# Will this change to a Trainium2 kernel pass its check?

The kernel runs 3 model parts in a row (gemma, jetmoe, whisper) on the 8 cores of one Trainium2 chip. It is written with Tile and Bass and kept as a source tree under src/, which a build step joins into one file. The check builds it, runs it in the instruction-level simulator with the race detector on, and compares the outputs with a reference. The source before the change passes.

## The change

~~~diff
--- a/src/common/ring.py
+++ b/src/common/ring.py
@@ -12,8 +12,8 @@
         self.n, self.pieces, self.slots = n, list(pieces), {}
         self.parts = [1] * len(self.pieces)
         self.used = {}
-    def feed(self, name, numbers, after=None, parts=1):
-        sync = self.nc.sync
+    def feed(self, name, numbers, after=None, parts=1, in_flight=None):
+        sync, issued = self.nc.sync, []
         with section(self.tc, name, after) as done:
             done(self.issued, 1, *(self.slots[slot] for slot in sorted({i % self.n for i in numbers})))
             sync.sem_inc(self.issued, 1)
@@ -24,12 +24,17 @@
                 dst, self.parts[i], width = self._place(i, shape), parts, shape[-1] // parts
                 for n in range(parts):
                     at = (slice(None),) * len(shape) + (ts(n, width),)
+                    if in_flight is not None and len(issued) >= in_flight:
+                        sync.wait_ge(*issued[-in_flight])
                     sync.dma_start(out=dst[at], in_=src[at]).then_inc(self.fed[i % self.n], 16)
+                    issued.append((self.fed[i % self.n], self._landed(i) - 16 * (parts - 1 - n)))
     def _place(self, i, shape):
         dst = self.slots[i % self.n][:, 0 : prod(shape)]
         return dst.rearrange("p (a d) -> p a d", a=shape[0]) if len(shape) == 2 else dst
     def wait(self, engine, i):
-        engine.wait_ge(self.fed[i % self.n], 16 * sum(self.parts[i % self.n : i + 1 : self.n]))
+        engine.wait_ge(self.fed[i % self.n], self._landed(i))
+    def _landed(self, i):
+        return 16 * sum(self.parts[i % self.n : i + 1 : self.n])
     def piece(self, i):
         self.used[i % self.n] = self.slots[i % self.n]
         return self.slots[i % self.n]
--- a/src/jetmoe/body.py
+++ b/src/jetmoe/body.py
@@ -23,7 +23,7 @@
 def preload(k, function):
     k.nc.scalar.preload_act_table(dict(silu=AF.Silu)[function])
 STAGES = dict(
-    preload=preload, resume=lambda k: k.resume(), squares=sum_squares, transpose=transpose_tile, gather=gather_tile, take=evacuate_tile, half=evacuate_half,
+    preload=preload, squares=sum_squares, transpose=transpose_tile, gather=gather_tile, take=evacuate_tile, half=evacuate_half,
     norms=norm_scales, prepare_scales=slot_scales_prepare, gathered=evacuate_gathered,
     products=shared_products, activate=shared_activate, turn=shared_turn, load_slots=load_slots_in_use,
 )
@@ -32,7 +32,7 @@
         "squares:0 transpose:0 gather:0 take:0",
         "transpose:1 gather:1 half:1:0:act half:1:1:dve squares:1 preload:silu",
         "products:0",
-        """norms:0:2 products:1 activate:0 activate:1 resume squares:2 transpose:2 gather:2 take:2 norms:2:3 turn:0
+        """norms:0:2 products:1 activate:0 activate:1 squares:2 transpose:2 gather:2 take:2 norms:2:3 turn:0
         products:2 activate:2 turn:1""",
     )
     play(k, order[step], STAGES)
--- a/src/jetmoe/layer.py
+++ b/src/jetmoe/layer.py
@@ -12,7 +12,6 @@
         super().__init__(program, "jetmoe", out, REGIONS, BANKS)
         self.x, self.x_rows, self.x_own = None, x_rows, None
         self.ws = {}
-        self.resume = None
         self.beside = []
         self.p = Pipeline(self)
         self.ring = Ring(program, RING, weight_pieces(self.ins))
--- a/src/schedule.py
+++ b/src/schedule.py
@@ -66,9 +66,6 @@
             run(routing, 1)
     return between
 def beside_output(gemma, moe, routing):
-    def resume():
-        feed(moe, (9, 11, 12), after=gemma.ex_out.release(gemma.rows_out[NT - 1]))
-    moe.resume = resume
     def between(t):
         if t == 0:
             load_shared(moe, 0)
@@ -81,7 +78,7 @@
         elif t == NT - 1:
             gemma.free("hid")
             gemma.own_tile()
-            feed(moe, (3,), after=gemma.ex_out.release(gemma.parts[1]), parts=BESIDE)
+            feed(moe, (3, 9, 11, 12), after=gemma.ex_out.release(gemma.parts[1]), parts=BESIDE, in_flight=3)
             moe.x = gemma.next
             moe.x_own = gemma.own
             moe.input_tiles()
~~~

## Review

The diff moves the feed of pieces 9, 11 and 12 from a resume step in the jetmoe order into the feed of piece 3 in src/schedule.py and adds an in_flight wait to Ring.feed. This look reads the hunk of src/schedule.py and what surrounds it: which feeds and releases stand before the changed feed?

~~~text
$ cat -n src/schedule.py | sed -n '1,80p'
1	from src.common.hw import N_BANKS, P, POOL
2	from src.common.order import run
3	from src.gemma import body as gemma_body
4	from src.gemma.config import NT
5	from src.gemma.down import keep_own, sent_rows, store as store_rows
6	from src.gemma.layer import Gemma
7	from src.jetmoe import body as jetmoe_body
8	from src.jetmoe.combine import collect, store as store_moe
9	from src.jetmoe.config import AHEAD, LAST, TB
10	from src.jetmoe.dispatch import spare_columns
11	from src.jetmoe.layer import Jetmoe
12	from src.jetmoe.loads import load_gates, load_shared, load_shared_down
13	from src.jetmoe.plan import KEPT, LATE, LATE_BANKS
14	from src.jetmoe.route import route
15	from src.whisper import body as whisper_body
16	from src.whisper.config import D as TEXT_WIDTH, T as TEXT_TOKENS
17	from src.whisper.layer import Whisper
18	BESIDE = 8
19	def schedule(program):
20	    with program.tc.manual_schedule():
21	        gemma = Gemma(program, program.outs[0])
22	        gemma_body.prologue(gemma)
23	        gemma_body.attention(gemma)
24	        moe = Jetmoe(program, program.outs[1], gemma.own_rows)
25	        moe.beside = [sent_rows(gemma)]
26	        gemma_body.projection_and_norm(gemma)
27	        gemma_body.first_units(gemma)
28	        load_gates(moe)
29	        load_shared(moe, 1)
30	        feed(moe, range(4, 9))
31	        routing = route(moe)
32	        gemma_body.other_units(gemma, beside_units(moe, routing))
33	        gemma_body.output(gemma, beside_output(gemma, moe, routing))
34	        jetmoe_body.last_tile(moe)
35	        gemma.ex_out.settle()
36	        gemma.free("late", "rows", "sums", "pair", "x1_own", "next")
37	        jetmoe_body.connect(moe, [P, TEXT_WIDTH])
38	        jetmoe_body.shared_expert(moe)
39	        moe.free("ws", "ws_first", "more")
40	        keep_own(gemma)
41	        feed(moe, (10,), [10, *range(moe.ring.n, len(moe.ring.pieces))])
42	        moe.routed_tiles()
43	    jetmoe_body.routed_expert(moe)
44	    text = Whisper(program, program.outs[2], moe.following[0:TEXT_TOKENS, :])
45	    with program.tc.manual_schedule():
46	        jetmoe_body.down_and_sums(moe, lambda: (whisper_body.first_stages(text), store_rows(gemma)))
47	        gemma.map.close()
48	        moe.map.let_go(*(bank for bank in range(N_BANKS) if bank not in LATE_BANKS))
49	        moe.free(*(region for region in moe.map.regions if region not in (*LATE, *KEPT)))
50	        whisper_body.token_path(
51	            text, moe.handed, lambda: jetmoe_body.finish_last(moe),
52	            [lambda: collect(moe, AHEAD), lambda: collect(moe, (LAST,))],
53	            [lambda: store_moe(moe, AHEAD), lambda: store_moe(moe, (LAST,))],
54	        )
55	def feed(moe, slots, pieces=None, **how):
56	    moe.slots(*slots)
57	    moe.ring.feed(f"ring{slots[0]}", pieces or slots, **how)
58	def beside_units(moe, routing):
59	    def between(n):
60	        if n == NT:
61	            moe.program.rank(POOL)
62	        elif n == 2 * NT:
63	            feed(moe, (0,))
64	            load_shared_down(moe)
65	        elif n > 2 * NT:
66	            run(routing, 1)
67	    return between
68	def beside_output(gemma, moe, routing):
69	    def resume():
70	        feed(moe, (9, 11, 12), after=gemma.ex_out.release(gemma.rows_out[NT - 1]))
71	    moe.resume = resume
72	    def between(t):
73	        if t == 0:
74	            load_shared(moe, 0)
75	            feed(moe, (1, 2))
76	            run(routing, 1)
77	        elif t == 1:
78	            gemma.free("got0")
79	            feed(moe, (13,), parts=BESIDE)
80	            run(routing)
~~~

Lines 55 to 57 show that feed first calls moe.slots and then Ring.feed; line 70 had pieces 9, 11 and 12 wait on the release of gemma.rows_out[NT - 1]. Taken from the diff's hunk in src/common/ring.py: how do feed, section, the issued and fed semaphores and wait fit together, and what clears or decrements a count?

~~~text
$ cat -n src/common/ring.py | sed -n '1,60p'
1	from math import prod
2	from typing import NamedTuple
3	from src.common.hw import ts
4	from src.common.sync import section
5	class Piece(NamedTuple):
6	    src: object
7	    shape: tuple
8	class Ring:
9	    def __init__(self, program, n, pieces):
10	        self.tc, self.nc, sems = program.tc, program.nc, program.sems
11	        self.fed, self.freed, self.issued = sems.ring("fed", n), sems.get("freed"), sems.get("issued")
12	        self.n, self.pieces, self.slots = n, list(pieces), {}
13	        self.parts = [1] * len(self.pieces)
14	        self.used = {}
15	    def feed(self, name, numbers, after=None, parts=1):
16	        sync = self.nc.sync
17	        with section(self.tc, name, after) as done:
18	            done(self.issued, 1, *(self.slots[slot] for slot in sorted({i % self.n for i in numbers})))
19	            sync.sem_inc(self.issued, 1)
20	            for i in numbers:
21	                if i >= self.n:
22	                    sync.wait_ge(self.freed, i - self.n + 1)
23	                src, shape = self.pieces[i]
24	                dst, self.parts[i], width = self._place(i, shape), parts, shape[-1] // parts
25	                for n in range(parts):
26	                    at = (slice(None),) * len(shape) + (ts(n, width),)
27	                    sync.dma_start(out=dst[at], in_=src[at]).then_inc(self.fed[i % self.n], 16)
28	    def _place(self, i, shape):
29	        dst = self.slots[i % self.n][:, 0 : prod(shape)]
30	        return dst.rearrange("p (a d) -> p a d", a=shape[0]) if len(shape) == 2 else dst
31	    def wait(self, engine, i):
32	        engine.wait_ge(self.fed[i % self.n], 16 * sum(self.parts[i % self.n : i + 1 : self.n]))
33	    def piece(self, i):
34	        self.used[i % self.n] = self.slots[i % self.n]
35	        return self.slots[i % self.n]
36	    def read(self):
37	        used, self.used = list(self.used.values()), {}
38	        return used
39	    def has_later(self, i):
40	        return i + self.n < len(self.pieces)
41	    def last_pieces(self):
42	        return [i for i in range(len(self.pieces)) if not self.has_later(i)]
43	class Sums:
44	    def __init__(self, banks, spans, width, stride):
45	        self.banks, self.spans, self.width, self.stride = banks, spans, width, stride
46	    def find(self, n):
47	        return next((b, n - first) for b, (first, count) in enumerate(self.spans) if first <= n < first + count)
48	    def opens(self, n):
49	        return self.find(n)[1] == 0
50	    def completes(self, n):
51	        b, place = self.find(n)
52	        return place == self.spans[b][1] - 1
53	    def __getitem__(self, n):
54	        b, place = self.find(n)
55	        return self.banks[b][:, place * self.stride : place * self.stride + self.width]
56	    def all_of(self, b):
57	        columns = self.banks[b][:, 0 : self.spans[b][1] * self.stride]
58	        return columns.rearrange("p (a s) -> p a s", s=self.stride)[:, :, 0 : self.width]
59	def spans(count, per_bank):
60	    return [(first, min(per_bank, count - first)) for first in range(0, count, per_bank)]
~~~

Line 27 of src/common/ring.py lets each part add 16 to one semaphore, fed[i % n], and no clear stands in lines 1 to 60; section comes from src/common/sync.py. The new wait would ask for a partial count while up to three parts of one piece are outstanding. How do the docs treat waits on one semaphore with several DMAs in flight?

~~~text
$ grep -rnE '[Ss]emaphore.*(race|in flight|DMA|dma|order)|in.order|out of order|FIFO' docs
(library or docs, not printed)
~~~

That grep did not show the rule on partial counts; it pointed to docs/SKILL.md lines 57 and 58, which concern software DMAs on the pool engine. Which page says when a wait value that other increments could reach is reported as a semaphore race, and whether DMAs of one queue finish in issue order?

~~~text
$ grep -rnE '[Ss]emaphore race|sem(aphore)?[- ]rac|(complete|finish|land|retire)s? (in|out of) (issue |program |any )?order|same (queue|ring).{0,40}order|partial count|different increments' docs
(library or docs, not printed)
~~~

The docs grep showed only docs/trainium-docs/memories/02-psum.md line 210, on compute engine queues, so the docs lines did not show the rule. From the diff's new wait on fed[i % n]: does the simulator or race detector in the library state what it does with semaphore waits that several outstanding DMA increments can satisfy?

~~~text
$ grep -rnE '[Ss]emaphore.?[Rr]ace|sem_race|SemRace|race_detect|RaceDetect|racy' lib/concourse
(library or docs, not printed)
~~~

The library grep pointed to lib/concourse/race_detector.pyi, where line 42 declares SemaphoreRace and line 112 the detector. Hazards from the diff: a partial count on fed that any outstanding part can reach; overwrite of slots 9, 11 and 12 without the rows_out release; the sync queue blocked earlier; parts of 9, 11 and 12 changed for waiters. What does this file say of waits and increments?

~~~text
$ cat -n lib/concourse/race_detector.pyi | sed -n '20,99p'
(library or docs, not printed)
~~~

Lines 41 to 42 only name SemaphoreRace as an exception; they did not show the rule for outstanding increments, which stays open. From the dropped line after=gemma.ex_out.release(gemma.rows_out[NT - 1]) and moe.slots in feed: where are rows_out, parts, ex_out.release, the slots and their regions defined and used?

~~~text
$ grep -rnE 'ex_out|rows_out|def release|def slots|RING\b|"slots|slot[0-9{]|REGIONS|def section|\.parts\b|def free|def tile\(|in_flight|\.wait_ge\(' src
src/jetmoe/dispatch.py:48:    k.nc.vector.wait_ge(p.scales, 1)
src/jetmoe/down.py:25:                k.nc.tensor.wait_ge(p.upped, need)
src/jetmoe/down.py:38:    engine(k.nc, which).wait_ge(p.full[g], 1)
src/jetmoe/down.py:46:    nc.tensor.wait_ge(p.cut[g], len(CUT_BANKS[g]))
src/jetmoe/down.py:48:        nc.tensor.wait_ge(p.rows[g - 1], 2)
src/jetmoe/down.py:57:    engine(k.nc, which).wait_ge(p.turned[g], u + 1)
src/jetmoe/body.py:75:        k.nc.tensor.wait_ge(p.upped, N_BANKS)
src/jetmoe/body.py:103:        k.nc.gpsimd.wait_ge(k.ring.freed, SEND_BEHIND)
src/jetmoe/body.py:141:    k.free("slot0", "slot1", "slot2", "last")
src/jetmoe/body.py:154:    k.free(*(f"slot{i}" for i in range(k.ring.n)))
src/jetmoe/config.py:22:RING = 14
src/jetmoe/layer.py:6:    AHEAD, BATCHES, CAP, D, DSL, FSJ, FSL, HIDDEN, IN_SBUF, LAST, ND, NF, N_GROUPS, OWN, PIECE, RING, T, TB, TURNS, batch_width,
src/jetmoe/layer.py:9:from src.jetmoe.plan import BANKS, REGIONS
src/jetmoe/layer.py:12:        super().__init__(program, "jetmoe", out, REGIONS, BANKS)
src/jetmoe/layer.py:18:        self.ring = Ring(program, RING, weight_pieces(self.ins))
src/jetmoe/layer.py:21:    def slots(self, *numbers):
src/jetmoe/layer.py:22:        self.ring.slots |= {i: self.tile(f"slot{i}", f"ring{i}", [P, PIECE]) for i in numbers}
src/jetmoe/layer.py:59:        self.free("slot10", "hsT", "hT")
src/jetmoe/layer.py:63:        self.free("slot13")
src/jetmoe/overflow.py:48:    def tile(name, shape, dtype=BF16):
src/jetmoe/shared.py:20:        nc.vector.wait_ge(p.tile3, 1)
src/jetmoe/shared.py:31:        nc.tensor.wait_ge(p.tile3, 2)
src/jetmoe/shared.py:37:        nc.scalar.wait_ge(p.tile3, 3)
src/jetmoe/shared.py:59:        k.nc.tensor.wait_ge(p.sent, b - 1)
src/jetmoe/shared.py:68:        k.nc.scalar.wait_ge(p.summed, b + 1)
src/jetmoe/plan.py:3:REGIONS = dict(
src/jetmoe/plan.py:28:    slot0=area("H1", 2 * SLOT, SLOT),
src/jetmoe/plan.py:29:    slot1=area("C", 0, SLOT),
src/jetmoe/plan.py:30:    slot2=area("C", SLOT, SLOT),
src/jetmoe/plan.py:31:    slot3=area("D0", 0, SLOT),
src/jetmoe/plan.py:32:    slot4=area("D3", 0, SLOT),
src/jetmoe/plan.py:33:    slot5=area("D3", SLOT, SLOT),
src/jetmoe/plan.py:34:    slot6=area("H0", 0, SLOT),
src/jetmoe/plan.py:35:    slot7=area("H0", SLOT, SLOT),
src/jetmoe/plan.py:36:    slot8=area("H0", 2 * SLOT, SLOT),
src/jetmoe/plan.py:37:    slot9=area("D2", 0, SLOT),
src/jetmoe/plan.py:38:    slot10=area("D2", SLOT, SLOT),
src/jetmoe/plan.py:39:    slot11=area("E", 0, SLOT),
src/jetmoe/plan.py:40:    slot12=area("D0", SLOT, SLOT),
src/jetmoe/plan.py:41:    slot13=area("G", 0, SLOT),
(82 lines in all)
~~~

src/jetmoe/plan.py lines 31, 37, 39 and 40 place slot3 at the start of D0, slot12 behind it in D0, slot9 in D2 and slot11 in E; the ex_out lines lay beyond the shown 40. Narrowed to src/gemma: which gemma tiles lie in D0, D2 and E, when are they freed, and how are ex_out, rows_out and parts set?

~~~text
$ grep -rnE '"(D0|D2|E|D)"|ex_out|rows_out|\.parts\b|\.free\(|def own_tile|between\(' src/gemma
src/gemma/down.py:12:    k.ex_out.scatter_rows(k.x1_own[:], k.x1[:])
src/gemma/down.py:18:        part, at = k.parts[c // 4], c % 4
src/gemma/down.py:20:            k.ex_out.release(part)
src/gemma/down.py:28:            k.ex_out.scatter_blocks(k.got[t][first * OWN : (c + 1) * OWN], src, n)
src/gemma/down.py:38:        out=k.rows_out[t][:], in0=k.y2[:], in1=k.y2[:], scale=1.0 / D, scalar=0.0, op0=ALU.mult, op1=ALU.add,
src/gemma/down.py:50:    scaled_sum(nc, k.rows_out[t][:], k.y2[:], r[:, 5:6], k.x1_own[:, t, :])
src/gemma/down.py:51:    hand_over_blocks(k.ex_out, k.next[t][:], k.rows_out[t][:])
src/gemma/down.py:52:    k.stream.store((k.own_rows[ts(t, P), :], k.rows_out[t][:]))
src/gemma/body.py:77:    k.free("w0", "mix")
src/gemma/body.py:83:            k.free("w1")
src/gemma/body.py:84:        between(n)
src/gemma/body.py:88:    k.ex_out = open_exchange(k, [k.x1_own, *k.got, *k.next], 1 + sum(map(len, SENT)) + 2 * NT, 4, "c")
src/gemma/body.py:93:        between(t)
src/gemma/body.py:95:    between(NT)
src/gemma/body.py:97:    between(NT + 1)
src/gemma/body.py:99:    between(NT + 2)
src/gemma/layer.py:84:        self.free("wo")
src/gemma/layer.py:88:        self.free("h2", "w2", "wr", "mid")
src/gemma/layer.py:92:        self.parts = [tile("parts", f"part{h}", [P, D // 2]) for h in range(2)]
src/gemma/layer.py:95:        self.rows_out = [tile("rows", f"row_out{t}", [P, COLS]) for t in range(NT)]
src/gemma/layer.py:103:    def own_tile(self):
src/gemma/layer.py:104:        self.free(*(f"w_down{q}" for q in range(4)), "hid_last", "hid_end")
src/gemma/plan.py:6:    x=area("D0"),
src/gemma/plan.py:8:    w_in=area("D2"),
src/gemma/plan.py:10:    wo=area("E"),
src/gemma/plan.py:17:    x1_own=area("D2", 13824, 2304),
src/gemma/plan.py:18:    hid=area("E", 0, 6912),
src/gemma/plan.py:20:    hid_end=area("E", SLOT, 768),
src/gemma/loads.py:42:    k.free(f"w{g}")
src/gemma/loads.py:50:    k.free("x", "xT", "w_in")
~~~

x1_own lies in D2 at 13824, hid and hid_end in E, x in D0 (plan lines 6, 17, 18, 20); hid and w_down are freed beside own_tile. The partial count decides first, since issued[-in_flight] waits on fed with later parts outstanding. Which docs lines say what happens when several DMAs add to one semaphore and a wait asks for less than their total?

~~~text
$ grep -rnE 'SemaphoreRace|[Ss]emaphore.{0,120}(several|two|multiple|concurrent|outstanding|unordered) (DMAs|increments|updates)|(several|two|multiple|concurrent|outstanding|other) (DMAs|DMA transfers|increments).{0,120}(sem|wait)|increments? (that )?(could|can|may) (reach|satisfy|meet)|any .{0,30}increments' docs
(library or docs, not printed)
~~~

The grep pointed to docs/trainium-docs/engines/05-dma-engines.md line 152, which says that a wait for a lower multiple of 16 can pass before the named DMA has landed when a later DMA, also in flight, shares the semaphore. This look reads around it: does the page say that the simulator reports such a wait, and does a wait that guards no data count?

~~~text
$ cat -n docs/trainium-docs/engines/05-dma-engines.md | sed -n '146,162p'
(library or docs, not printed)
~~~

Line 152 shows the ambiguous count for two DMAs in flight on one semaphore, and line 147 that the engines of one DMA finish independently; the lines read did not show whether the simulator reports a wait that guards no data. The hazard of memory is next, from the plan lines of the grep: which gemma tiles stand in D0, D2 and E beside slots 3, 9, 11 and 12, and at which offsets?

~~~text
$ cat -n src/gemma/plan.py | sed -n '1,60p'
1	from src.common.arena import SLOT, area
2	REGIONS = dict(
3	    late=area("A", 0, 4416),
4	    rows=area("B"),
5	    mid=area("C"),
6	    x=area("D0"),
7	    xT=area("D1"),
8	    w_in=area("D2"),
9	    mix=area("D3"),
10	    wo=area("E"),
11	    h2=area("F"),
12	    wr=area("G"),
13	    w0=area("H0"),
14	    w1=area("H1"),
15	    w2=area("H2"),
16	    **{f"w_down{q}": area("D0 D1 D2", 10368 * q, 10368) for q in range(4)},
17	    x1_own=area("D2", 13824, 2304),
18	    hid=area("E", 0, 6912),
19	    hid_last=area("D3", 16384, 1536),
20	    hid_end=area("E", SLOT, 768),
21	    sums=area("C", 2 * SLOT, 1152),
22	    pair=area("H2", 0, 2304),
23	    **{f"got{t}": area("F G", at, 4608) for t, at in enumerate((18432, 9216, 4608, 0))},
24	    parts=area("F G", 13824, 4608),
25	    own=area("D0 D1", 16384, 4608),
26	    next=area("H2", 2304, 16384),
27	)
28	BANKS = dict(
29	    xT=(0, 1, 6), rot=7, k=2, v=3, q=(4, 5), scores=6, pT=1, mix=7,
30	    gain_a=3, row=(5, 1, 1, 1), y=(2, 3), sum_y=0, x1T=0, r2=6,
31	    gate=(4, 2), up=(5, 3),
32	    gate_pipe=(0, 2, 4), up_pipe=(1, 3, 5),
33	    y2=(0, 1, 2, 3, 4, 5), sum_y2=7,
34	)
~~~

Plan lines 16 to 18 put w_down in D0 D1 D2, hid at E 0 and x1_own at D2 13824; slot9 starts at D2 0 and slot11 at E 0, so w_down and hid, freed at the hunk, are among the predecessors. From the import in src/common/ring.py line 4: does section order the feed behind the readers of those freed tiles, and does after add a wait?

~~~text
$ cat -n src/common/sync.py | sed -n '1,60p'
1	from contextlib import contextmanager
2	from concourse import mybir
3	from src.common.hw import SP, engine
4	class Semaphores:
5	    def __init__(self, tc):
6	        self.tc, self.held = tc, {}
7	    def get(self, name):
8	        if name not in self.held:
9	            self.held[name] = self.tc.alloc_semaphore(name)
10	        return self.held[name]
11	    def ring(self, name, n):
12	        return [self.get(f"{name}{i}") for i in range(n)]
13	    def engines(self, *names):
14	        return [self.get(f"by_{name}") for name in names]
15	@contextmanager
16	def section(tc, name, after=None):
17	    listed = {}
18	    def done(sem, value, *tiles):
19	        listed.setdefault((sem, value), []).extend(tile[:] for tile in tiles)
20	    with tc.tile_critical(name=name, done=listed) as inner:
21	        if after is not None:
22	            start_after(tc, inner, after)
23	        yield done
24	def start_after(tc, instruction, earlier, reason="(no reason given)"):
25	    info = mybir.DependencyInfo(mybir.DependencyClass.Sync, mybir.DependencyReason.DATA)
26	    tc.add_manual_dep(instruction, earlier.ins.name, info, reason=reason)
27	def no_wait(tc, later, earlier, reason):
28	    tc.declare_no_dep(later.ins, earlier.ins, reason=reason)
29	def look_back(nc, *spent, on=SP):
30	    waiter = engine(nc, on)
31	    waiter.keepalive_nop([waiter.lower_ap(tile[:]) for tile in spent])
32	def in_turn(completed, jobs, first=0):
33	    for n, (on, issue, sem) in enumerate(jobs):
34	        on.wait_ge(completed, first + n + 1)
35	        issue().then_inc(sem, 1)
36	class Signals:
37	    def __init__(self, sems, *names, **rings):
38	        self.owed = []
39	        for name in names:
40	            setattr(self, name, sems.get(name))
41	        for name, n in rings.items():
42	            setattr(self, name, sems.ring(name, n))
43	    def __call__(self, instruction, *sems):
44	        queue = [*self.owed, *sems]
45	        if queue:
46	            instruction.then_inc(queue[0], 1)
47	        self.owed = queue[1:]
48	    def settle(self, issue):
49	        while self.owed:
50	            self(issue())
~~~

src/common/sync.py lines 16 to 27 show after becoming a synchronised dependency and the section a tile_critical; how tile_critical waits for readers of freed tiles was not shown and stays open. The new wait on fed is the case of docs/trainium-docs/engines/05-dma-engines.md line 152: two DMAs in flight share one semaphore. What does the check report for the changed kernel?

## Verdict

1. The change drops resume, feeds pieces 9, 11 and 12 with piece 3 in eight parts each, and makes sync wait for an earlier part once three parts are issued.
2. Before, Ring.feed issued the parts without waits between them (src/common/ring.py lines 25 to 27). The consumer's wait (line 32) asked for 16 times the sum of parts, so every part counted.
3. Memory: slots 3 and 12 lie in D0, slot 9 in D2, slot 11 in E (src/jetmoe/plan.py lines 31 to 40). In src/gemma/plan.py, w_down and hid (lines 16, 18) are freed at the hunk. The value of SLOT and the waits made by tile_critical were not read, so this hazard is open, likely harmless.
4. Blocking: the in_flight waits ask for increments of DMAs already issued on sync, so they add no cycle of their own. The release of parts[1] already gated piece 3; its position was not read.
5. Count: before part n=3 of piece 3, issued[-3] is part 0, with value 16*8 - 16*(8-1-0) = 16 on fed[3]. Parts 0, 1 and 2 each add 16 to that semaphore and may all be in flight. The engines finish independently, so increments of parts 1 and 2 can fill the count before part 0 has landed (05-dma-engines.md lines 147 to 152).
6. This weighs most: nothing orders those increments, and the detector has SemaphoreRace (race_detector.pyi line 42). A semaphore race is likely reported, although this wait guards no data.

Forecast: semaphore race.

## The check

~~~text
tile_stack_gemma_jetmoe_whisper_b.py: 50 modules, 3254 lines
E   concourse.bass_interp.WorkerRaceCondition: Worker process crashed during simulation: 1 (exit code 1), 2 (exit code 1), 3 (exit code 1), 4 (exit code 1), 5 (exit code 1), 6 (exit code 1), 7 (exit code 1), 8 (exit code 1)
E   Worker 1 raised bass_rust.SemaphoreRace: SP (I-4446) waits for semaphore $194 fed3 >= 16, which can be met by SP (I-4442) (incremented it to 16) and also by SP (I-4444) (incremented it to 48): on hardware the wait may pass after either.
E   (The other workers' errors are in this exception's `raised`, and on stderr.)
1 failed
~~~

## Finding the cause

The check reports SemaphoreRace: SP I-4446 waits fed3 >= 16, which I-4442 (to 16) and I-4444 (to 48) can meet. The cure considered is to issue parts in turn over the pieces, so that each outstanding DMA has its own semaphore. Which callers over src/ pass parts or in_flight, and which use fed, parts, _landed or ring.feed?

~~~text
$ grep -rnE 'feed\(|in_flight|_landed|parts=|self\.parts|\.fed\b|ring\.wait|BESIDE|PIECE|def weight_pieces|SLOT =|resume' src
src/jetmoe/body.py:8:    AHEAD, BATCHES, COMPLETE, DOWN, E, HALVES, HIDDEN, LAST, N_GROUPS, N_PIECES, SEND_BEHIND, SENDS, SHARED_AT, SUMS_AT, TB,
src/jetmoe/body.py:73:        p.down = Reader(k.ring, k.nc.tensor, p, 2 * N_PIECES, len(DOWN), P)
src/jetmoe/body.py:83:    last = [n for n in range(first, end) if not k.ring.has_later(2 * N_PIECES + n)]
src/jetmoe/body.py:85:        done(p.spent, count + 1, k.ring.slots[(2 * N_PIECES + n) % k.ring.n])
src/jetmoe/config.py:19:PIECE = 2 * UNIT
src/jetmoe/config.py:20:N_PIECES = ND * F // PIECE
src/jetmoe/config.py:21:BLOCKS_PER_PIECE = PIECE // P
src/jetmoe/config.py:33:SEND_BEHIND = 2 * N_PIECES + COMPLETE[0] + 1
src/jetmoe/layer.py:6:    AHEAD, BATCHES, CAP, D, DSL, FSJ, FSL, HIDDEN, IN_SBUF, LAST, ND, NF, N_GROUPS, OWN, PIECE, RING, T, TB, TURNS, batch_width,
src/jetmoe/layer.py:21:        self.ring.slots |= {i: self.tile(f"slot{i}", f"ring{i}", [P, PIECE]) for i in numbers}
src/jetmoe/routed.py:6:    BANKWISE, BLOCKS_PER_PIECE, CAP, ND, NF, N_PIECES, PER_BANK, STRIDE, TB,
src/jetmoe/routed.py:17:        self.reader = Reader(k.ring, k.nc.tensor, p, phase * N_PIECES, N_PIECES, P)
src/jetmoe/routed.py:21:            i, at = divmod(j * NF + f, BLOCKS_PER_PIECE)
src/jetmoe/loads.py:6:from src.jetmoe.config import DOWN, DSL, E, FSJ, FSL, ND, N_PIECES, OWN, PIECE, ROWS, TB
src/jetmoe/loads.py:23:def weight_pieces(ins):
src/jetmoe/loads.py:27:        pieces += [Piece(v[:, ts(c, PIECE)], (PIECE,)) for c in range(N_PIECES)]
src/whisper/cross_attn.py:40:    invert(k.nc, stats, in_parts=j == 1)
src/whisper/loads.py:51:    k.stream.section("ld_whisper2", k.next_loads, after=k.mark["swapped"], in_flight=lambda i: IN_FLIGHT)
src/schedule.py:18:BESIDE = 8
src/schedule.py:30:        feed(moe, range(4, 9))
src/schedule.py:41:        feed(moe, (10,), [10, *range(moe.ring.n, len(moe.ring.pieces))])
src/schedule.py:55:def feed(moe, slots, pieces=None, **how):
src/schedule.py:57:    moe.ring.feed(f"ring{slots[0]}", pieces or slots, **how)
src/schedule.py:63:            feed(moe, (0,))
src/schedule.py:72:            feed(moe, (1, 2))
src/schedule.py:76:            feed(moe, (13,), parts=BESIDE)
src/schedule.py:81:            feed(moe, (3, 9, 11, 12), after=gemma.ex_out.release(gemma.parts[1]), parts=BESIDE, in_flight=3)
src/gemma/layer.py:92:        self.parts = [tile("parts", f"part{h}", [P, D // 2]) for h in range(2)]
src/gemma/plan.py:24:    parts=area("F G", 13824, 4608),
src/common/arena.py:5:SLOT = 8192
src/common/stream.py:18:    def section(self, name, loads, after=None, in_flight=lambda i: SLOTS):
src/common/stream.py:28:                    if i >= in_flight(i):
src/common/stream.py:29:                        sync.wait_ge(*pieces[i - in_flight(i)])
src/common/ring.py:11:        self.fed, self.freed, self.issued = sems.ring("fed", n), sems.get("freed"), sems.get("issued")
src/common/ring.py:13:        self.parts = [1] * len(self.pieces)
src/common/ring.py:15:    def feed(self, name, numbers, after=None, parts=1, in_flight=None):
src/common/ring.py:24:                dst, self.parts[i], width = self._place(i, shape), parts, shape[-1] // parts
src/common/ring.py:27:                    if in_flight is not None and len(issued) >= in_flight:
src/common/ring.py:28:                        sync.wait_ge(*issued[-in_flight])
src/common/ring.py:29:                    sync.dma_start(out=dst[at], in_=src[at]).then_inc(self.fed[i % self.n], 16)
(47 lines in all)
~~~

The error names an SP wait on fed3, a wait that Ring.feed issues. This look reads the changed feed as it now stands in src/common/ring.py: in which order do the freed wait, the parts entry, the in_flight wait, the DMA and the issued entry come, and which exact lines would an interleaved loop replace?

~~~text
$ cat -n src/common/ring.py | sed -n '15,40p'
15	    def feed(self, name, numbers, after=None, parts=1, in_flight=None):
16	        sync, issued = self.nc.sync, []
17	        with section(self.tc, name, after) as done:
18	            done(self.issued, 1, *(self.slots[slot] for slot in sorted({i % self.n for i in numbers})))
19	            sync.sem_inc(self.issued, 1)
20	            for i in numbers:
21	                if i >= self.n:
22	                    sync.wait_ge(self.freed, i - self.n + 1)
23	                src, shape = self.pieces[i]
24	                dst, self.parts[i], width = self._place(i, shape), parts, shape[-1] // parts
25	                for n in range(parts):
26	                    at = (slice(None),) * len(shape) + (ts(n, width),)
27	                    if in_flight is not None and len(issued) >= in_flight:
28	                        sync.wait_ge(*issued[-in_flight])
29	                    sync.dma_start(out=dst[at], in_=src[at]).then_inc(self.fed[i % self.n], 16)
30	                    issued.append((self.fed[i % self.n], self._landed(i) - 16 * (parts - 1 - n)))
31	    def _place(self, i, shape):
32	        dst = self.slots[i % self.n][:, 0 : prod(shape)]
33	        return dst.rearrange("p (a d) -> p a d", a=shape[0]) if len(shape) == 2 else dst
34	    def wait(self, engine, i):
35	        engine.wait_ge(self.fed[i % self.n], self._landed(i))
36	    def _landed(self, i):
37	        return 16 * sum(self.parts[i % self.n : i + 1 : self.n])
38	    def piece(self, i):
39	        self.used[i % self.n] = self.slots[i % self.n]
40	        return self.slots[i % self.n]
~~~

The grep lists one ring feed with in_flight, src/schedule.py line 81, and one other with parts, line 76, which names a single piece; the read shows lines 20 to 30 issuing all parts of a piece in a row. The grep also shows src/common/stream.py lines 28 and 29 with a like wait: which semaphore does each outstanding DMA use there?

~~~text
$ cat -n src/common/stream.py | sed -n '1,45p'
1	from typing import NamedTuple
2	from src.common.hw import SP, engine
3	from src.common.sync import section, start_after
4	SLOTS = 24
5	class Load(NamedTuple):
6	    tiles: list
7	    pieces: list
8	def load(tile, src, dst=None):
9	    return Load([tile], [(tile[:] if dst is None else dst, src)])
10	def load_in_steps(tile, src, step):
11	    cuts = [slice(i, i + step) for i in range(0, src.shape[1], step)]
12	    return Load([tile], [(tile[:, cut], src[:, cut]) for cut in cuts])
13	class Stream:
14	    def __init__(self, tc, sems):
15	        self.tc, self.nc, self.sems = tc, tc.nc, sems
16	        self.slots = sems.ring("load", SLOTS)
17	        self.turn = 0
18	    def section(self, name, loads, after=None, in_flight=lambda i: SLOTS):
19	        sync, pieces, count = self.nc.sync, [], [0] * SLOTS
20	        with section(self.tc, name, after) as done:
21	            for tiles, parts in loads:
22	                for dst, src in parts:
23	                    slot, self.turn = self.turn, (self.turn + 1) % SLOTS
24	                    count[slot] += 16
25	                    i, at = len(pieces), (self.slots[slot], count[slot])
26	                    done(*at, *tiles)
27	                    pieces.append(at)
28	                    if i >= in_flight(i):
29	                        sync.wait_ge(*pieces[i - in_flight(i)])
30	                    sync.dma_start(out=dst, in_=src).then_inc(at[0], 16)
31	    def behind(self, loads, after):
32	        for n, (dst, src) in enumerate(piece for _, pieces in loads for piece in pieces):
33	            start = self.nc.sync.dma_start(out=dst, in_=src)
34	            if n == 0:
35	                start_after(self.tc, start.ins, after, "keep bulk loads out of the exchange's way")
36	    def aside(self, *pieces):
37	        for dst, src in pieces:
38	            self.nc.scalar.dma_start(out=dst, in_=src)
39	    def store(self, *pieces, which=SP):
40	        for dst, src in pieces:
41	            engine(self.nc, which).dma_start(out=dst, in_=src)
~~~

src/common/stream.py lines 23 to 30 turn to the next of 24 semaphores at each DMA before the wait at line 29, so neighbouring outstanding DMAs there count on different semaphores; Ring.feed does not. Does the kernel pass when Ring.feed takes the parts in turn over the pieces 3, 9, 11 and 12?

SP instruction I-4446 waits for fed3 >= 16, which I-4442 (to 16) and I-4444 (to 48) can both meet. The change to Ring.feed set this off. The inner loop at lines 25 to 30 of src/common/ring.py issues all eight parts of piece 3 in a row, each adding 16 to fed3. Before part 3, lines 27 and 28 wait for issued[-3], part 0, with the count 16*8 - 16*(8 - 1 - 0) = 16, while parts 0, 1 and 2 may be outstanding on that semaphore. The engines of a DMA finish independently, so the count names no part. With parts taken in turn over four pieces, any three neighbouring DMAs use three different semaphores, and part n+1 of a piece is issued after a wait for its part n.

~~~diff
--- a/src/common/ring.py
+++ b/src/common/ring.py
@@ -17,12 +17,12 @@
         with section(self.tc, name, after) as done:
             done(self.issued, 1, *(self.slots[slot] for slot in sorted({i % self.n for i in numbers})))
             sync.sem_inc(self.issued, 1)
-            for i in numbers:
-                if i >= self.n:
-                    sync.wait_ge(self.freed, i - self.n + 1)
-                src, shape = self.pieces[i]
-                dst, self.parts[i], width = self._place(i, shape), parts, shape[-1] // parts
-                for n in range(parts):
+            for n in range(parts):
+                for i in numbers:
+                    if n == 0 and i >= self.n:
+                        sync.wait_ge(self.freed, i - self.n + 1)
+                    src, shape = self.pieces[i]
+                    dst, self.parts[i], width = self._place(i, shape), parts, shape[-1] // parts
                     at = (slice(None),) * len(shape) + (ts(n, width),)
                     if in_flight is not None and len(issued) >= in_flight:
                         sync.wait_ge(*issued[-in_flight])
~~~

The SemaphoreRace on fed3 should go, because each in_flight wait then has one outstanding DMA on its semaphore. The kernel likely passes; the hazard left open is the order of slots 9, 11 and 12 behind readers of the tiles freed at the hunk, which was not read through.

~~~text
tile_stack_gemma_jetmoe_whisper_b.py: 50 modules, 3254 lines
Relative error of output 0 in the simulator: 8.000e-03
Relative error of output 1 in the simulator: 9.048e-03
Relative error of output 2 in the simulator: 1.020e-02
1 passed
~~~

## Why

In src/common/ring.py the changed Ring.feed issued the eight parts of piece 3 in a row, each adding 16 to fed3. Before the fourth part, SP waited for fed3 >= 16, meant as the landing of the first, although the second and third had been issued on the same semaphore. The failed run raised SemaphoreRace: the wait could be met by I-4442, which brought fed3 to 16, or by I-4444, which brought it to 48. The patch exchanged the two loops, so parts went in turn over pieces 3, 9, 11 and 12, and that run passed with in_flight=3 kept.

In these runs, the in-flight wait on a ring semaphore failed where DMAs issued between the awaited one and the wait counted on that same semaphore, and held where they counted on others.

Read before the verdict: src/schedule.py:1-80, src/common/ring.py:1-60, lib/concourse/race_detector.pyi:20-99, docs/trainium-docs/engines/05-dma-engines.md:146-162, src/gemma/plan.py:1-60, src/common/sync.py:1-60.
